# Will this change to a Trainium2 kernel pass its check?

The kernel runs 3 model parts in a row (opt350, modernb, gemma1b) on the 8 cores of one Trainium2 chip. It is written with Tile and Bass and kept as a source tree under src/, which a build step joins into one file. The check builds it, runs it in the instruction-level simulator with the race detector on, and compares the outputs with a reference. The source before the change passes.

## The change

~~~diff
--- a/src/common/arena.py
+++ b/src/common/arena.py
@@ -17,7 +17,7 @@
 class Arena:
     def __init__(self, nc):
         self.nc = nc
-        self.placed = {}
+        self.placed, self.bytes, self.exposed = {}, {}, []
         self.duos = [nc.alloc_psum_tensor(f"duo{i}", [128, 1024], F32) for i in range(4)]
     def place(self, name, span, at, shape, dtype=BF):
         first, room = SPANS[span]
@@ -27,7 +27,15 @@
         assert at % 32 == 0 and at + size <= room, (name, at, size, room)
         t = self.nc.alloc_sbuf_tensor_at(name, list(shape), dtype, offset=first + at)
         self.placed[name] = t
+        self.bytes[t.name] = (first + at, first + at + size)
         return t
+    def expose(self, *tensors):
+        self.exposed += [self.bytes[t.name] for t in tensors]
+    def private(self, t):
+        if t.name not in self.bytes:
+            return True
+        lo, hi = self.bytes[t.name]
+        return all(hi <= a or b <= lo for a, b in self.exposed)
     def tensors(self):
         return [*self.placed.values(), *self.duos]
 
--- a/src/common/rings.py
+++ b/src/common/rings.py
@@ -11,6 +11,12 @@
         return i, self.duos[i]
     def give(self, i, *marks):
         self.credit[i] = marks
+class Side:
+    def __init__(self, duo):
+        self.duo, self.credit = duo, []
+    def take(self, pe):
+        pe.see(*self.credit)
+        return self.duo
 def as_bf16(duo):
     return duo.bitcast(BF)
 
--- a/src/common/section.py
+++ b/src/common/section.py
@@ -8,7 +8,10 @@
     def close(self, tensors):
         self.closer.eng.wait_ge(*self.closer.last()).then_inc(self.cx.fin, 1)
         self.count += 1
-        self.done[(self.cx.fin, self.count)] = [t[:] for t in tensors]
+        return self.set(self.count, tensors)
+    def set(self, count, tensors):
+        self.done[(self.cx.fin, count)] = [t[:] for t in tensors]
+        return count
     def free(self, marks, *tensors):
         self.closer.see(*marks)
         self.close(tensors)
@@ -19,12 +22,15 @@
     before = {i.name for i in nc.all_instructions()}
     state = Open(cx, closer)
     with cx.tc.tile_critical(name=name, done=state.done):
+        entered = state.close([])
         yield state
         for lane in cx.lanes:
             if lane is not closer and lane.n:
                 closer.see(lane.last())
         seen = names_in(i for i in nc.all_instructions() if i.name not in before)
         early = {ap.tensor.name for aps in state.done.values() for ap in aps}
-        state.close([t for t in cx.mem.tensors() if t.name in seen - early])
+        late = [t for t in cx.mem.tensors() if t.name in seen - early]
+        state.set(entered, [t for t in late if cx.mem.private(t)])
+        state.close([t for t in late if not cx.mem.private(t)])
     cx.in_order()
 
--- a/src/gemma1b/plan.py
+++ b/src/gemma1b/plan.py
@@ -68,6 +68,7 @@
     t.y2T = small("y2T", [128, KT, TOK], bf)
     t.y2 = small("y2", [TOK, D], bf)
     assert at <= 26176, at
+    m.expose(t.rows, t.x2, t.x2all, t.part_out, t.parts, t.y2)
     return t
 def cache(cx, name, s, tile):
     return (tile, cx.ins[f"gemma1b_{name}_past"][s, 0, :, :].rearrange("(p b) e -> p b e", b=BLK))
--- a/src/modernb/layer.py
+++ b/src/modernb/layer.py
@@ -20,7 +20,8 @@
         cx.read_pids(cx.act)
         r, duo = cx.ring.take(cx.pe)
         cx.ring.give(r, bands.finish(cx, m, m.edge, m.built, m.tables, duo))
-        cx.marks["vcols"] = turn_vectors(cx, cx.later_vec, cx.side.duo, N_FIRST, N_ROWS)
+        cx.marks["vcols"] = turn_vectors(cx, cx.later_vec, cx.side.take(cx.pe), N_FIRST, N_ROWS)
+        cx.side.credit = [cx.marks["vcols"]]
 def slots(cx, m):
     with section(cx, "modernb_slots"):
         bands.clear_slots(cx, m)
--- a/src/modernb/plan.py
+++ b/src/modernb/plan.py
@@ -56,6 +56,7 @@
     t.y1T = m.place("m_y1T", "act", 2560, [128, KT, 16])
     t.rows = m.place("m_rows", "act", 29728, [16, D])
     t.yT = m.place("m_yT", "act", 29152, [128, KT, OWN])
+    m.expose(*t.kv, t.first, t.last, t.mine, t.rows, t.y1)
     return t
 def rows(cx, t, names):
     return {n: (getattr(t, n)[:], cx.ins[f"modernb_w_{n[1:]}"][:, :].rearrange("(j p) n -> p j n", p=128)) for n in names}
--- a/src/opt350/layer.py
+++ b/src/opt350/layer.py
@@ -35,7 +35,7 @@
         r, acc = t.open
         marks = out_projection(cx, t, t.w, acc)
         loads()
-        warm(cx, 6, cx.side.duo)
+        warm(cx, 6, cx.side.take(cx.pe))
         s, duo = cx.ring.take(cx.pe)
         t.x1 = first_norm(cx, t, acc, marks, duo)
         cx.ring.give(r, t.scaled[0], t.scaled[1])
--- a/src/opt350/plan.py
+++ b/src/opt350/plan.py
@@ -39,6 +39,7 @@
     t.part_in = [[m.place(f"o_part_in{h}{d}", "act", 23552 + 768 * (3 * h + d), [128, 4, OWN]) for d in range(3)]
                  for h in (0, 1)]
     t.tmp = m.place("o_tmp", "act", 3584, [OWN, D], F32)
+    m.expose(t.mixT, t.heads, t.x1T, t.x1P, t.y0, *t.part_out[0], *t.part_out[1], *t.part_in[0], *t.part_in[1])
     return t
 def qkv_loads(cx, t):
     ins = cx.ins
--- a/src/schedule.py
+++ b/src/schedule.py
@@ -1,8 +1,8 @@
-from types import SimpleNamespace
 from src.common import exchange
 from src.common.arena import F32
 from src.common.consts import build_consts32, place_consts
 from src.common.core import Core
+from src.common.rings import Side
 from src.common.section import section
 from src.gemma1b import layer as gemma
 from src.gemma1b import plan as gemma_plan
@@ -20,12 +20,13 @@
 def run(tc, ins, outs):
     nc = tc.nc
     cx = Core(tc, ins, outs)
-    cx.side = SimpleNamespace(duo=cx.duos[3], credit=[])
+    cx.side = Side(cx.duos[3])
     cx.stat = cx.mem.place("stat", "const", 7168, [128, 64], F32)
     place_consts(cx)
     t, m, g = opt_plan.place(cx), modernb_plan.place(cx), gemma_plan.place(cx)
     y0_in = cx.mem.place("y0_in", "west", 0, [96, 7, 1024])
     y1_in = cx.mem.place("y1_in", "west", 0, [48, 7, 768])
+    cx.mem.expose(y0_in, y1_in)
     acc = cx.duos[3]
     flat = lambda x: x[:, :, :].rearrange("p a c -> p (a c)")
     with exchange.alltoall(cx, t.heads[:], t.mixT[:], "R p (S c) -> S p R c"):
~~~

## Review

The diff changes section() so that tensors in private bytes are handed over by a count set at the section's entry. What does src/common/section.py show of the order of the closer, the done table and the critical block before the change?

~~~text
$ cat -n src/common/section.py | sed -n '1,40p'
1	from contextlib import contextmanager
2	def names_in(instructions):
3	    aps = [getattr(a, "bass_ap", None) for i in instructions for a in (*i.ins, *i.outs)]
4	    return {ap.tensor.name for ap in aps if ap is not None}
5	class Open:
6	    def __init__(self, cx, closer):
7	        self.cx, self.closer, self.done, self.count = cx, closer, {}, 0
8	    def close(self, tensors):
9	        self.closer.eng.wait_ge(*self.closer.last()).then_inc(self.cx.fin, 1)
10	        self.count += 1
11	        self.done[(self.cx.fin, self.count)] = [t[:] for t in tensors]
12	    def free(self, marks, *tensors):
13	        self.closer.see(*marks)
14	        self.close(tensors)
15	@contextmanager
16	def section(cx, name, closer=None):
17	    nc, closer = cx.nc, closer or cx.pool
18	    cx.in_order()
19	    before = {i.name for i in nc.all_instructions()}
20	    state = Open(cx, closer)
21	    with cx.tc.tile_critical(name=name, done=state.done):
22	        yield state
23	        for lane in cx.lanes:
24	            if lane is not closer and lane.n:
25	                closer.see(lane.last())
26	        seen = names_in(i for i in nc.all_instructions() if i.name not in before)
27	        early = {ap.tensor.name for aps in state.done.values() for ap in aps}
28	        state.close([t for t in cx.mem.tensors() if t.name in seen - early])
29	    cx.in_order()
~~~

section.py lines 8 to 11 show close() waiting on closer.last() and then incrementing cx.fin; with the change, section() also calls it once before it yields to the body. From the names section, side, last and fin in the diff: where do sections open, which use the side duo, and where are last, fin, and in_order defined?

~~~text
$ grep -rnE 'section\(|\.side|def (last|see|in_order|mark|reset)|\.fin\b|class |\.free\(|ahead|duos\[|ring\.take' src
src/opt350/layer.py:4:from src.common.ahead import warm
src/opt350/layer.py:31:    t.open = cx.ring.take(cx.pe)
src/opt350/layer.py:34:    with section(cx, "opt350_project"):
src/opt350/layer.py:38:        warm(cx, 6, cx.side.duo)
src/opt350/layer.py:39:        s, duo = cx.ring.take(cx.pe)
src/opt350/layer.py:44:    with section(cx, "opt350_up_own", cx.sp):
src/opt350/layer.py:48:    with section(cx, "opt350_peers") as body:
src/opt350/layer.py:53:        body.free([t.up_free], t.wup)
src/opt350/layer.py:55:    with section(cx, "opt350_peers_rest"):
src/opt350/layer.py:58:    acc = cx.duos[3]
src/opt350/layer.py:59:    with section(cx, "opt350_down_own") as body:
src/opt350/layer.py:64:        body.free([t.down_free], t.wdown)
src/opt350/probs.py:13:        r, duo = ring.take(pe)
src/opt350/attention.py:9:    acc = (cx.duos[3][:, 512:1024], cx.duos[3][:, 0:512])
src/opt350/attention.py:11:    cx.marks["vcols"] = turn_vectors(cx, t.vec, cx.side.duo, 0, N_FIRST)
src/opt350/attention.py:12:    cx.side.credit = [cx.marks["vcols"]]
src/opt350/attention.py:44:    r, duo = cx.ring.take(cx.pe)
src/opt350/ffn.py:14:        r, duo = ring.take(pe)
src/opt350/ffn.py:49:        r, duo = ring.take(pe)
src/opt350/scores.py:14:    r, duo = ring.take(pe)
src/opt350/scores.py:43:    pe, act, side = cx.pe, cx.act, cx.side
src/opt350/qkv.py:8:    i, duo = ring.take(pe)
src/opt350/qkv.py:26:    i, duo = ring.take(pe)
src/opt350/qkv.py:38:    i, duo = ring.take(pe)
src/gemma1b/layer.py:4:from src.common.ahead import load_table
src/gemma1b/layer.py:18:    with section(cx, "gemma1b_projections"):
src/gemma1b/layer.py:22:    with section(cx, "gemma1b_keys0", cx.sp):
src/gemma1b/layer.py:25:    with section(cx, "gemma1b_loads"):
src/gemma1b/layer.py:34:    with section(cx, "gemma1b_keys1"):
src/gemma1b/layer.py:39:    with section(cx, "gemma1b_attention"):
src/gemma1b/layer.py:41:        r, duo = cx.ring.take(cx.pe)
src/gemma1b/layer.py:55:    with section(cx, "gemma1b_mlp"):
src/gemma1b/layer.py:56:        r, duo = cx.ring.take(cx.pe)
src/gemma1b/layer.py:61:def last(cx, g):
src/gemma1b/layer.py:62:    with section(cx, "gemma1b_finish"):
src/gemma1b/mlp.py:21:    r, duo = ring.take(pe)
src/gemma1b/mlp.py:35:    r, duo = ring.take(pe)
src/gemma1b/project.py:9:    r, duo = ring.take(pe)
src/gemma1b/enter.py:24:    r, duo = ring.take(pe)
src/gemma1b/finish.py:10:    r, duo = ring.take(pe)
(93 lines in all)
~~~

The result showed sections with closers Pool or cx.sp and several uses of the side duo, but not the definitions of last, see, in_order and fin. From cx in section.py and Core in schedule.py: in which lines of src/common do these lie?

~~~text
$ grep -rnE 'def |class |fin\b' src/common/core.py
5:class Core:
6:    def __init__(self, tc, ins, outs):
15:        self.fin = tc.alloc_semaphore("fin")
24:    def in_order(self):
26:    def read_pids(self, *lanes):
~~~

The diff changes two uses of the side duo in opt350/layer.py line 38 and modernb/layer.py line 23. What stands around the warm call in src/opt350/layer.py, and how does the section order lie there?

~~~text
$ cat -n src/opt350/layer.py | sed -n '10,75p'
10	from src.opt350.project import first_norm, open_projection, out_projection
11	from src.opt350.second_norm import rest as norm_rest
12	from src.opt350.second_norm import second_norm
13	def begin(cx, t):
14	    cx.read_pids(cx.dve)
15	    t.loaded = cx.stream.run(plan.qkv_loads(cx, t))
16	    cx.stream.limit, cx.stream.size = FULL
17	    t.w = cx.stream.run({**plan.small_loads(cx, t), **plan.out_load(cx, t), **plan.up_loads(cx, t, 0, 1)})
18	    cx.later_vec = load_vectors(cx, cx.sp, LATER_VECTORS)
19	    t.w.update(cx.stream.run({**plan.up_loads(cx, t, 1, 2), **plan.down_loads(cx, t)}))
20	    build_consts(cx)
21	    t.masks = build_masks(cx, t)
22	    t.w["xown"] = plan.load_own(cx, t)
23	    t.vec = load_vectors(cx, cx.act, FIRST_VECTORS)
24	    dve = cx.dve
25	    dve.tick(dve.eng.memset(t.shift[:], 0.0))
26	    t.ones = dve.tick(dve.eng.memset(t.v[:, :, :, 64:65], 1.0))
27	def heads(cx, t):
28	    warm(cx, 10)
29	    attention(cx, t)
30	def open_project(cx, t):
31	    t.open = cx.ring.take(cx.pe)
32	    open_projection(cx, t, t.w, t.open[1])
33	def project(cx, t, loads):
34	    with section(cx, "opt350_project"):
35	        r, acc = t.open
36	        marks = out_projection(cx, t, t.w, acc)
37	        loads()
38	        warm(cx, 6, cx.side.duo)
39	        s, duo = cx.ring.take(cx.pe)
40	        t.x1 = first_norm(cx, t, acc, marks, duo)
41	        cx.ring.give(r, t.scaled[0], t.scaled[1])
42	        cx.ring.give(s, *t.x1)
43	def up_own(cx, t):
44	    with section(cx, "opt350_up_own", cx.sp):
45	        cx.pe.see(*t.x1)
46	        t.hid_own = hidden(cx, t, t.w, t.x1T[:], 0, 1, [])
47	def peers(cx, t, loads):
48	    with section(cx, "opt350_peers") as body:
49	        t.hid_peers = hidden(cx, t, t.w, t.x1P[:].rearrange("p d j c -> p j d c"), 1, 3, [])
50	        t.up_free = cx.pe.last()
51	        down_turned(cx, t, t.w, 0, t.hid_peers)
52	        loads()
53	        body.free([t.up_free], t.wup)
54	def peers_rest(cx, t):
55	    with section(cx, "opt350_peers_rest"):
56	        down_turned(cx, t, t.w, 1, t.hid_peers)
57	def down_own(cx, t):
58	    acc = cx.duos[3]
59	    with section(cx, "opt350_down_own") as body:
60	        own_base(cx, t, acc, t.w)
61	        down(cx, t, t.w, acc, t.hid_own)
62	        marks = add_peers(cx, t, acc)
63	        t.down_free = cx.pe.last()
64	        body.free([t.down_free], t.wdown)
65	        warm(cx, 24)
66	        second_norm(cx, t, acc, marks)
67	def rest(cx, t):
68	    norm_rest(cx, t)
~~~

opt350/layer.py line 38 warms the side duo before ring.take, and core.py line 15 allocates fin and line 24 begins in_order. From those and the schedule.py hunks: which work runs between the sections, inside or outside them, and what order do run() and its exchanges give?

~~~text
$ cat -n src/schedule.py | sed -n '1,80p'
1	from types import SimpleNamespace
2	from src.common import exchange
3	from src.common.arena import F32
4	from src.common.consts import build_consts32, place_consts
5	from src.common.core import Core
6	from src.common.section import section
7	from src.gemma1b import layer as gemma
8	from src.gemma1b import plan as gemma_plan
9	from src.modernb import layer as modernb
10	from src.modernb import plan as modernb_plan
11	from src.opt350 import layer as opt
12	from src.opt350 import plan as opt_plan
13	def store(cx, out, own, slots, rows, lo, hi):
14	    nc = cx.nc
15	    nc.sync.dma_start(out=out[lo:hi, :], in_=own[lo:hi, :])
16	    theirs = out[rows:8 * rows, :].rearrange("(r p) f -> p r f", p=rows)[lo:hi]
17	    nc.sync.dma_start(out=theirs, in_=slots[lo:hi], cond=cx.sp.pid == 0)
18	def to_zero_rows(cx, slots, src, lo, hi, long=False):
19	    return exchange.to_zero(cx, [slots[lo:hi, r, :] for r in range(7)], src[lo:hi, :], long=long)
20	def run(tc, ins, outs):
21	    nc = tc.nc
22	    cx = Core(tc, ins, outs)
23	    cx.side = SimpleNamespace(duo=cx.duos[3], credit=[])
24	    cx.stat = cx.mem.place("stat", "const", 7168, [128, 64], F32)
25	    place_consts(cx)
26	    t, m, g = opt_plan.place(cx), modernb_plan.place(cx), gemma_plan.place(cx)
27	    y0_in = cx.mem.place("y0_in", "west", 0, [96, 7, 1024])
28	    y1_in = cx.mem.place("y1_in", "west", 0, [48, 7, 768])
29	    acc = cx.duos[3]
30	    flat = lambda x: x[:, :, :].rearrange("p a c -> p (a c)")
31	    with exchange.alltoall(cx, t.heads[:], t.mixT[:], "R p (S c) -> S p R c"):
32	        with section(cx, "opt350_heads"):
33	            opt.begin(cx, t)
34	            modernb.begin(cx, m)
35	            build_consts32(cx)
36	            opt.heads(cx, t)
37	    tokens = [[flat(t.x1P[:, d, 4 * h:4 * h + 4, :]) for d in range(3)] for h in (0, 1)]
38	    with exchange.four(cx, tokens[0] + tokens[1]) as peers:
39	        modernb.constants(cx, m, lambda: opt.open_project(cx, t))
40	        opt.project(cx, t, lambda: modernb.weights(cx, m, 1, [t.heads_in]))
41	        for h in (0, 1):
42	            peers.send(tokens[h], [flat(t.x1T[:, 4 * h:4 * h + 4, :])] * 3, h == 1)
43	    with exchange.four(cx, [flat(x) for half in t.part_in for x in half]) as peers:
44	        opt.up_own(cx, t)
45	        opt.peers(cx, t, lambda: (modernb.weights(cx, m, 2, [t.started]), gemma.key_weights(cx, g, t)))
46	        peers.send([flat(x) for x in t.part_in[0]], [flat(x) for x in t.part_out[0]], False)
47	        opt.peers_rest(cx, t)
48	        peers.send([flat(x) for x in t.part_in[1]], [flat(x) for x in t.part_out[1]], True)
49	        modernb.slots(cx, m)
50	    pieces = lambda x: [flat(x[:, 6 * h:6 * h + 6, :]) for h in (0, 1)]
51	    links = {-2: ([flat(m.kv[0])], [flat(m.last)]), -1: (pieces(m.kv[1]), pieces(m.mine)),
52	             1: (pieces(m.kv[2]), pieces(m.mine)), 2: ([flat(m.kv[3])], [flat(m.first)])}
53	    with exchange.neighbours(cx, links):
54	        opt.down_own(cx, t)
55	        gemma.first_weights(cx, g, t)
56	        modernb.keys(cx, m, t.y0, t.y0_marks, lambda: opt.rest(cx, t))
57	    with to_zero_rows(cx, y0_in, t.y0, 0, 48):
58	        modernb.queries(cx, m)
59	        gemma.turn_first(cx, g, t)
60	        modernb.windows(cx, m, acc)
61	    modernb.attention(cx, m, acc)
62	    gemma.attention_weights(cx, g, m)
63	    store(cx, outs[0], t.y0, y0_in, 96, 0, 48)
64	    with exchange.alltoall(cx, g.rows[:], m.rows[:], "R (S t) c -> S (R t) c"):
65	        modernb.feed(cx, m, acc)
66	    with to_zero_rows(cx, y1_in, m.y1, 0, 48):
67	        modernb.out(cx, m, acc)
68	        gemma.turn_second(cx, g)
69	    x2 = g.x2[:].rearrange("p j c -> p (j c)")
70	    with exchange.gather(cx, g.x2all[:].rearrange("p r j c -> p r (j c)"), x2, "R p c -> S p R c"):
71	        gemma.attention(cx, g, m)
72	    store(cx, outs[1], m.y1, y1_in, 48, 0, 48)
73	    with exchange.to_zero(cx, [g.parts[:, r, :] for r in range(7)], g.part_out[:]):
74	        gemma.feed(cx, g)
75	    with to_zero_rows(cx, y0_in, t.y0, 48, 96, long=True):
76	        pass
77	    store(cx, outs[0], t.y0, y0_in, 96, 48, 96)
78	    gemma.last(cx, g)
79	    nc.sync.dma_start(out=outs[2][:, :], in_=g.y2[:])
~~~

schedule.py lines 31 to 41 place opt350_heads first, then modernb.constants and opt.project inside the four exchange. modernb/layer.py hunk 20 changes the side duo there. What in modernb/layer.py is read in constants that an earlier section wrote, and which waits are on those lines?

~~~text
$ cat -n src/modernb/layer.py | sed -n '1,72p'
1	from concourse import mybir
2	from src.common.consts import N_FIRST, N_ROWS, turn_vectors
3	from src.common.section import section
4	from src.common.ahead import load_table
5	from src.modernb import bands, mlp, plan, qkv, scores, window
6	from src.modernb.enter import enter
7	from src.modernb.mix import mix
8	from src.modernb.probs import close_probs, open_probs
9	from src.modernb.project import add_heads, open_sum, second_norm
10	Gelu = mybir.ActivationFunctionType.Gelu_apprx_tanh
11	def begin(cx, m):
12	    m.w.update(cx.stream.run(plan.loads(cx, m, 0)))
13	    m.edge = cx.mem.place("m_edge", "act", 30 * 1024, [128, 512])
14	    m.tables = bands.load_turns(cx, m)
15	    m.built = bands.build(cx, m, m.edge)
16	    cx.dve.tick(cx.dve.eng.memset(m.v[:, :, :, 64:65], 1.0))
17	def constants(cx, m, first):
18	    with section(cx, "modernb_constants", cx.sp):
19	        first()
20	        cx.read_pids(cx.act)
21	        r, duo = cx.ring.take(cx.pe)
22	        cx.ring.give(r, bands.finish(cx, m, m.edge, m.built, m.tables, duo))
23	        cx.marks["vcols"] = turn_vectors(cx, cx.later_vec, cx.side.duo, N_FIRST, N_ROWS)
24	def slots(cx, m):
25	    with section(cx, "modernb_slots"):
26	        bands.clear_slots(cx, m)
27	def weights(cx, m, batch, after):
28	    m.w.update(cx.stream.run(plan.loads(cx, m, batch), after=after))
29	def keys(cx, m, y0, ready, meanwhile):
30	    with section(cx, "modernb_keys"):
31	        r, duo = cx.ring.take(cx.pe)
32	        mark = enter(cx, m, y0, ready, duo)
33	        cx.ring.give(r, mark, m.xT_mark)
34	        meanwhile()
35	        qkv.keys_values(cx, m, m.w, [mark], [])
36	def queries(cx, m):
37	    with section(cx, "modernb_queries", cx.sp):
38	        cx.read_pids(cx.sp)
39	        m.q_mark = qkv.queries(cx, m, m.w)
40	def windows(cx, m, acc):
41	    with section(cx, "modernb_windows", cx.sp):
42	        m.pad = cx.pool.tick(cx.pool.eng.memset(m.pT[:, 1152:1216], 0.0))
43	        m.opened = scores.open_scores(cx, m, [])
44	        open_sum(cx, m, acc, [])
45	        m.kv_free = [window.cut(cx, cx.dve, m, 0, 6), window.cut(cx, cx.act, m, 6, 6)]
46	def attention(cx, m, acc):
47	    with section(cx, "modernb_attention") as body:
48	        scores.close_scores(cx, m, m.opened, [m.kv_free[0], m.q_mark])
49	        scores.lower(cx, m)
50	        v = window.values(cx, m, [m.kv_free[1]])
51	        probs = open_probs(cx, m, [])
52	        aug = scores.shift(cx, m)
53	        p = close_probs(cx, m, probs, aug)
54	        load_table(cx, Gelu)
55	        mixT = mix(cx, m, [*p, *v, m.pad])
56	        m.heads_free = add_heads(cx, m, m.w, acc, [mixT])
57	        m.h2_mark = second_norm(cx, m, acc, m.heads_free)
58	        body.free([m.heads_free], m.wo)
59	def feed(cx, m, acc):
60	    with section(cx, "modernb_mlp") as body:
61	        hid = mlp.gate_up(cx, m, m.w, [m.h2_mark])
62	        m.up_free = cx.pe.last()
63	        body.free([m.up_free], m.wgate, m.wup)
64	        mlp.down(cx, m, m.w, acc, hid)
65	def out(cx, m, acc):
66	    with section(cx, "modernb_out"):
67	        mlp.turn_out(cx, m, [mlp.keep(cx, m, acc)])
~~~

For the tiles listed at the entry count, the kernel itself now has to order the body's accesses against later sections. From turn_vectors and warm in the printed layers: where do src/common files read constants, and which definitions carry a see or a wait?

~~~text
$ grep -rnE 'def |see\(|wait_ge|tick\(|credit|marks\[' src/common
src/common/turn.py:4:def affine_out(lane, cx, out, src, gain, bias=None):
src/common/turn.py:7:        return lane.tick(lane.eng.activation(out, src, Identity, scale=gain, **kw))
src/common/turn.py:9:        return lane.tick(lane.eng.tensor_scalar_mul(out, src, gain))
src/common/turn.py:10:    return lane.tick(lane.eng.tensor_scalar(out, src, gain, bias, op0=ALU.mult, op1=ALU.add))
src/common/turn.py:11:def turn_rows(cx, bank, rows, tiles, n, right, ready):
src/common/turn.py:13:    pe.see(*ready)
src/common/turn.py:16:    return pe.tick(last)
src/common/norm.py:5:    def __init__(self, tile, rows, chunks, at=0):
src/common/norm.py:12:def row_stats(cx, st, parts, eps):
src/common/norm.py:15:        dve.see(mark)
src/common/norm.py:16:        dve.tick(dve.eng.bn_stats(st.word[c], src))
src/common/norm.py:17:    dve.see(dve.last())
src/common/norm.py:19:    pool.see(dve.tick(dve.eng.tensor_scalar_add(st.var, st.var, eps)))
src/common/norm.py:21:    return rstd, pool.tick(pool.eng.tensor_scalar(st.off, st.mean, st.rstd, -1.0, op0=ALU.mult, op1=ALU.mult))
src/common/norm.py:22:def scale_rows(lane, cx, out, src, st, ready):
src/common/norm.py:23:    lane.see(*ready)
src/common/norm.py:25:        return lane.tick(lane.eng.activation(out, src, Identity, bias=st.off, scale=st.rstd))
src/common/norm.py:26:    return lane.tick(lane.eng.tensor_scalar(out, src, st.mean, st.rstd, op0=ALU.subtract, op1=ALU.mult))
src/common/norm.py:27:def affine_rows(cx, out, tmp, src, st, gain, bias, ready):
src/common/norm.py:29:    dve.see(*ready)
src/common/norm.py:31:    return dve.tick(dve.eng.scalar_tensor_tensor(out, tmp, st.rstd, bias, op0=ALU.mult, op1=ALU.add))
src/common/section.py:2:def names_in(instructions):
src/common/section.py:6:    def __init__(self, cx, closer):
src/common/section.py:8:    def close(self, tensors):
src/common/section.py:9:        self.closer.eng.wait_ge(*self.closer.last()).then_inc(self.cx.fin, 1)
src/common/section.py:12:    def free(self, marks, *tensors):
src/common/section.py:13:        self.closer.see(*marks)
src/common/section.py:16:def section(cx, name, closer=None):
src/common/section.py:25:                closer.see(lane.last())
src/common/arena.py:18:    def __init__(self, nc):
src/common/arena.py:22:    def place(self, name, span, at, shape, dtype=BF):
src/common/arena.py:31:    def tensors(self):
src/common/colnorm.py:4:def sum_tiles(cx, bank, src, ready):
src/common/colnorm.py:6:    pe.see(*ready)
src/common/colnorm.py:10:    return pe.tick(last)
src/common/colnorm.py:11:def sum_down(cx, cell, src, ones, ready):
src/common/colnorm.py:13:    pe.see(*ready)
src/common/colnorm.py:17:    return pe.tick(last)
src/common/colnorm.py:18:def spread_power(cx, t, n, cell, wide, count, eps, ready):
src/common/colnorm.py:20:    dve.see(*ready)
(120 lines in all)
~~~

modernb/layer.py lines 17 to 23 show turn_vectors on the side duo in the constants section, and the src/common list was cut, so last and see are open still. opt350/attention.py lines 9 to 12 use duos[3] twice: who reads that duo in opt350_heads after the vcols mark?

~~~text
$ cat -n src/opt350/attention.py | sed -n '1,60p'
1	from src.common.consts import N_FIRST, turn_vectors
2	from src.opt350.mix import normalize, turn_mix, weigh
3	from src.opt350.probs import exponents
4	from src.opt350.qkv import project, turn_pair
5	from src.opt350.scores import lower, score, shift
6	def attention(cx, t):
7	    t.turned, t.qk, t.values = [], [], []
8	    t.low, t.augmented, t.weights, t.peaks = {}, {}, {}, {}
9	    acc = (cx.duos[3][:, 512:1024], cx.duos[3][:, 0:512])
10	    turn_pair(cx, t, 0)
11	    cx.marks["vcols"] = turn_vectors(cx, t.vec, cx.side.duo, 0, N_FIRST)
12	    cx.side.credit = [cx.marks["vcols"]]
13	    project(cx, t, 0)
14	    turn_pair(cx, t, 1)
15	    cx.pe.see(t.ones)
16	    first_pass(cx, t, 0)
17	    first_pass(cx, t, 1)
18	    project(cx, t, 1)
19	    turn_pair(cx, t, 2)
20	    shift(cx, t, 0)
21	    first_pass(cx, t, 2)
22	    shift(cx, t, 1)
23	    first_pass(cx, t, 3)
24	    exponents(cx, t, 0)
25	    exponents(cx, t, 1)
26	    project(cx, t, 2)
27	    t.east_free = cx.pe.last()
28	    score(cx, t, "4a")
29	    score(cx, t, "5a")
30	    shift(cx, t, 2)
31	    exponents(cx, t, 2)
32	    score(cx, t, "4b", "5b")
33	    lower(cx, t, 4)
34	    lower(cx, t, 5)
35	    shift(cx, t, 3)
36	    exponents(cx, t, 3)
37	    shift(cx, t, 4)
38	    exponents(cx, t, 4)
39	    for i in (0, 1, 2):
40	        full = weigh(cx, t, i, acc[0])
41	    first = normalize(cx, t, 0, acc[0], full)
42	    shift(cx, t, 5)
43	    exponents(cx, t, 5)
44	    r, duo = cx.ring.take(cx.pe)
45	    cx.pe.see(t.augmented[5])
46	    full = weigh(cx, t, 3, acc[1])
47	    full = weigh(cx, t, 4, acc[1])
48	    turn_mix(cx, t, 0, duo, [first])
49	    full = weigh(cx, t, 5, acc[1])
50	    second = normalize(cx, t, 1, acc[1], full)
51	    cx.ring.give(r, turn_mix(cx, t, 1, duo, [second]))
52	def first_pass(cx, t, i):
53	    score(cx, t, i)
54	    lower(cx, t, i)
~~~

attention.py lines 50 and 51 hand the mark named second from normalize on acc[1] to turn_mix, so PE likely sees it. turn_vectors, called on lines 9 to 12 of this file and modernb/layer.py line 23, and imported from consts: what does it read, write and see, and how are vectors loaded?

~~~text
$ cat -n src/common/consts.py | sed -n '14,90p'
14	    cx.spare = m.place("spare", "const", 7424, [1, 16], F32)
15	    cx.mhalf = m.place("mhalf", "const", 9760, [128, 48], F32)
16	    return [cx.ident, cx.ones, cx.ident32, cx.ones32, cx.odd, cx.vrows, cx.mhalf]
17	def diagonal(cx, t, rows, cols, step=1, first=0):
18	    pool = cx.pool
19	    pool.do(pool.eng.memset(t[:], 0.0))
20	    return pool.tick(pool.eng.affine_select(
21	        t[0:rows, 0:cols], t[0:rows, 0:cols], pattern=[[-step, cols]], compare_op=ALU.not_equal,
22	        fill=1.0, base=-first, channel_multiplier=1))
23	def build_consts(cx):
24	    pool = cx.pool
25	    cx.marks["ident"] = diagonal(cx, cx.ident, 128, 128)
26	    cx.marks["ones"] = pool.tick(pool.eng.memset(cx.ones[:], 1.0))
27	    pool.tick(pool.eng.memset(cx.mhalf[:], -0.5))
28	    cx.marks["odd"] = diagonal(cx, cx.odd, 96, 48, step=2, first=1)
29	def build_consts32(cx):
30	    pool = cx.pool
31	    cx.marks["ident32"] = diagonal(cx, cx.ident32, 128, 128)
32	    cx.marks["ones32"] = pool.tick(pool.eng.memset(cx.ones32[:], 1.0))
33	def numbered(*sizes):
34	    out, first = [], 0
35	    for name, n in sizes:
36	        out.append((name, first, n))
37	        first += n
38	    return out
39	VECTORS = numbered(
40	    ("opt350_b_q", 1), ("opt350_b_k", 1), ("opt350_b_v", 1), ("opt350_g_a", 8), ("opt350_b_a", 8), ("opt350_b_up", 8),
41	    ("modernb_g_a", 6), ("modernb_g_m", 6),
42	    ("gemma1b_g_a", 9), ("gemma1b_g_a2", 9), ("gemma1b_g_m", 9), ("gemma1b_g_m2", 9),
43	    ("gemma1b_g_qn", 2), ("gemma1b_g_kn", 2), ("gemma1b_cos", 1), ("gemma1b_sin", 1),
44	)
45	FIRST_VECTORS, LATER_VECTORS = VECTORS[:6], VECTORS[6:]
46	N_FIRST, N_ROWS = LATER_VECTORS[0][1], VECTORS[-1][1] + VECTORS[-1][2]
47	ROW = {name: (first, n) for name, first, n in VECTORS}
48	def column(cx, name, i=0):
49	    first, n = ROW[name]
50	    assert i < n
51	    return cx.vcols[:, first + i:first + i + 1]
52	def columns(cx, name):
53	    first, n = ROW[name]
54	    return cx.vcols[:, first:first + n]
55	def load_vectors(cx, lane, vectors):
56	    sem = cx.vec_sem[lane is cx.act]
57	    for name, first, n in vectors:
58	        src = cx.ins[name]
59	        flat = src[:, :].flatten() if len(src.shape) == 2 else src[:]
60	        lane.eng.dma_start(out=cx.vrows[first:first + n, :], in_=flat.rearrange("(r f) -> r f", f=128)).then_inc(sem, 16)
61	    return (sem, 16 * len(vectors))
62	def turn_vectors(cx, loaded, duo, first, end):
63	    pe, dve = cx.pe, cx.dve
64	    pe.see(loaded, cx.marks["ident"])
65	    bank = duo[:, 0:64].bitcast(BF)[:, 0:end]
66	    full = pe.tick(pe.eng.transpose(bank, cx.vrows[0:end, :], cx.ident[0:end, 0:end]))
67	    dve.see(full)
68	    return dve.tick(dve.eng.tensor_copy(cx.vcols[:, first:end], bank[:, first:end]))
~~~

consts.py lines 62 to 68 show PE waiting on the load and the ident mark, then DVE copying into vcols. The sharper question from section.py line 9 and the closers cx.pool and cx.sp: can entry increments of fin by two lanes overtake each other, or does core.py's in_order, named in section.py, order them?

~~~text
$ cat -n src/common/core.py | sed -n '1,50p'
1	from src.common.arena import Arena
2	from src.common.lanes import Lane
3	from src.common.rings import DuoRing
4	from src.common.stream import Stream
5	class Core:
6	    def __init__(self, tc, ins, outs):
7	        nc = tc.nc
8	        self.tc, self.nc, self.ins, self.outs = tc, nc, ins, outs
9	        self.pe = Lane(tc, nc.tensor, "pe")
10	        self.act = Lane(tc, nc.scalar, "act")
11	        self.dve = Lane(tc, nc.vector, "dve")
12	        self.pool = Lane(tc, nc.gpsimd, "pool")
13	        self.sp = Lane(tc, nc.sync, "sp")
14	        self.lanes = (self.pe, self.act, self.dve, self.pool, self.sp)
15	        self.fin = tc.alloc_semaphore("fin")
16	        self.mem = Arena(nc)
17	        self.duos = self.mem.duos
18	        self.stream = Stream(tc, self.sp)
19	        self.ring = DuoRing(self.duos[:3])
20	        self.marks = {}
21	        self.vec_sem = [tc.alloc_semaphore("vec_sp"), tc.alloc_semaphore("vec_act")]
22	        self.own_sem = tc.alloc_semaphore("own")
23	        self.turn_sem = tc.alloc_semaphore("turn")
24	    def in_order(self):
25	        self.tc.no_sync_barrier()
26	    def read_pids(self, *lanes):
27	        for lane in lanes:
28	            lane.pid = lane.eng.partition_id()
~~~

core.py lines 24 and 25 show in_order as a barrier whose name says no sync, so those lines did not show an order of increments between lanes. From done and tile_critical in section.py: how does the library treat counts of one done semaphore across critical blocks and closers?

~~~text
$ grep -rnE 'done(=|\[|`| semaphore)|tile_critical.*done|done.*(count|wait|semaphore|critical)' docs
(library or docs, not printed)
~~~

The grep pointed to docs/trainium-docs/programming-models/02-tile.md, lines 135 to 160, where values of a done key are counted from the section entry and sections may share a semaphore; an order between lanes is not yet shown. Do these lines say who must order increments of a shared semaphore, and what a finished tile no longer waits for?

~~~text
$ cat -n docs/trainium-docs/programming-models/02-tile.md | sed -n '133,168p'
(library or docs, not printed)
~~~

Line 157 of 02-tile.md bears on the question: where a body waits with wait_ge for a semaphore listed in done=, Tile raises the value by what that semaphore had counted when the section began; and an increment of fin, which is listed and comes from this core's own engines, is held back while the section before has not reached its full count. Lane order on fin is closed. Marks inside gemma, mlp.py and stream, plus the body of warm, were not read and stay open. Does the run agree with a pass?

## Verdict

1. section() now increments fin at entry and lists there the tensors outside the exposed bytes, except those that body.free has listed; Tile's edge waits for them no longer cover the body, so the kernel's own order, such as marks, must. Before, they waited for the last close (section.py lines 23 to 28).
2. fin: closers are Pool or cx.sp. By 02-tile.md line 157, an increment of fin, which is listed in done= and incremented by this core's own engines, is held back while the section before has not reached its full count. This closes the mixed count, and limits overlap likely to neighbouring sections.
3. Side duo, the heaviest risk: turn_vectors ends in a DVE read of duos[3] (consts.py line 68), and warm in opt350_project (opt350/layer.py line 38) likely overwrites it. The edge wait guarded that; now Side.take makes PE see the vcols mark, credited in modernb/layer.py. Closed.
4. Heads to constants: normalize reads acc[1] of the same duo; its mark second goes to turn_mix (attention.py lines 50, 51) before PE reaches turn_vectors. PE also sees the load and ident (consts.py line 64). Likely closed; turn_mix was not read.
5. Up_own sees t.x1; modernb attention gets kv_free, q_mark and m.pad; feed gets h2_mark. These handovers carry marks.
6. Open: bodies in gemma, stream.run's ordering on reused bytes, keep in modernb_out without a passed mark, and whether the exposed list is complete. Exchanged and stored tiles in schedule.py lines 31 to 79 match the expose calls. Weighed as small, so it likely passes.

Forecast: passes.

## The check

~~~text
tile_stack_opt350_modernb_gemma1b.py: 50 modules, 2094 lines
Relative error of output 0 in the simulator: 3.932e-03
Relative error of output 1 in the simulator: 6.187e-03
Relative error of output 2 in the simulator: 8.921e-03
1 passed
~~~

## What the pass rests on

The check passed on all three outputs, which agrees with a pass but shows no cause. The strongest guard found is the vcols credit of the side duo. From the import of warm in opt350/layer.py line 4: which bytes of the duo does warm write, and with which engine and waits?

~~~text
$ cat -n src/common/ahead.py | sed -n '1,30p'
1	def warm(cx, n, duo=None):
2	    pe = cx.pe
3	    pe.see(cx.marks["ones"])
4	    duo = duo or cx.ring.take(pe)[1]
5	    rhs = cx.ones[:].unsqueeze(1).to_broadcast([128, 4, 128])
6	    for _ in range(n):
7	        last = pe.eng.matmul(duo[:, 0:512], lhsT=cx.ones[:], rhs=rhs, start=True, stop=True)
8	    return pe.tick(last)
9	def load_table(cx, function):
10	    act = cx.act
11	    act.see(cx.marks["ones"])
12	    act.tick(act.eng.activation(cx.spare[0:1, 0:1], cx.ones[0:1, 0:1], function))
~~~

Also from opt350/layer.py lines 32 and 36: before warm, PE runs out_projection and, in the section ahead, open_projection. Do these lines in src/opt350/project.py make PE see any DVE mark later than vcols, which would cover the credit by another path?

~~~text
$ cat -n src/opt350/project.py | sed -n '1,50p'
1	from src.common.consts import column
2	from src.common.norm import Stats, row_stats, scale_rows
3	from src.common.turn import affine_out, turn_rows
4	from src.opt350.config import EPS, KT, OWN
5	def add_row(cx, t, acc, i, ready):
6	    pe = cx.pe
7	    pe.see(*ready)
8	    for n in (0, 1):
9	        cut = slice(n * 512, (n + 1) * 512)
10	        pe.eng.matmul(acc[0:OWN, cut], lhsT=cx.ones[OWN:OWN + 1, 0:OWN], rhs=t.gm[OWN:OWN + 1, i, cut], start=True, stop=False)
11	def open_projection(cx, t, w, acc):
12	    pe = cx.pe
13	    add_row(cx, t, acc, 0, [w["rows0"], cx.marks["ones"]])
14	    pe.see(w["xown"])
15	    for n in (0, 1):
16	        cut = slice(n * 512, (n + 1) * 512)
17	        pe.eng.matmul(acc[0:OWN, cut], lhsT=cx.ident[0:OWN, 0:OWN], rhs=t.xown[:, cut], start=False, stop=False)
18	def out_projection(cx, t, w, acc):
19	    pe = cx.pe
20	    pe.see(w["wo"])
21	    marks = []
22	    for n in (0, 1):
23	        cut = slice(n * 512, (n + 1) * 512)
24	        for s in range(KT):
25	            last = pe.eng.matmul(acc[0:OWN, cut], lhsT=t.heads[:, s, :], rhs=t.wo[:, s, cut], start=False, stop=s == KT - 1)
26	            if n == s == 0:
27	                t.heads_in = pe.tick(last)
28	        marks.append(pe.tick(last))
29	    return marks
30	def first_norm(cx, t, acc, marks, duo):
31	    st = Stats(cx.stat, OWN, 2)
32	    halves = [acc[0:OWN, 0:512], acc[0:OWN, 512:1024]]
33	    rstd, off = row_stats(cx, st, list(zip(halves, marks)), EPS)
34	    a = scale_rows(cx.act, cx, t.xn[:, 0:512], halves[0], st, [off])
35	    b = scale_rows(cx.dve, cx, t.xn[:, 512:1024], halves[1], st, [rstd])
36	    out, t.scaled = [], (a, b)
37	    for lane, first, n, at in ((cx.dve, 0, 5, 0), (cx.act, 5, 3, 512)):
38	        bank = duo[:, at:at + n * OWN]
39	        full = turn_rows(cx, bank, lambda j: t.xn[:, (first + j) * 128:(first + j + 1) * 128], n, OWN,
40	                         cx.ident[0:OWN, 0:OWN], [a, b])
41	        lane.see(full)
42	        for j in range(n):
43	            gain, bias = column(cx, "opt350_g_a", first + j), column(cx, "opt350_b_a", first + j)
44	            out.append(affine_out(lane, cx, t.x1T[:, first + j, :], bank[:, j * OWN:(j + 1) * OWN], gain, bias))
45	    return out
~~~

In ahead.py lines 2 to 8, warm makes PE see the ones mark and write duo[:, 0:512]; the bank of consts.py line 65 lies within columns 0:64 of it. The printed project.py lines show no see of vcols before warm. Does the run report a race once the side credit is not seen there?

The credit seen by Side.take before warm in opt350_project guards the DVE tensor_copy of consts.py line 68, which reads bytes within columns 0:64 of duos[3] at the end of modernb_constants. The duos are private, so duo3 is now listed at the entry count of modernb_constants, which does not cover that read. Without the credit, PE's matmuls in warm write duo[:, 0:512] with no wait for that DVE read, and the race detector should report a RaceCondition between the PE write and the DVE read.

~~~diff
--- a/src/opt350/layer.py
+++ b/src/opt350/layer.py
@@ -35,7 +35,7 @@
         r, acc = t.open
         marks = out_projection(cx, t, t.w, acc)
         loads()
-        warm(cx, 6, cx.side.take(cx.pe))
+        warm(cx, 6, cx.side.duo)
         s, duo = cx.ring.take(cx.pe)
         t.x1 = first_norm(cx, t, acc, marks, duo)
         cx.ring.give(r, t.scaled[0], t.scaled[1])
~~~

data race: the detector likely names RaceCondition on duo3, between the PE matmul of warm in opt350_project and the DVE tensor_copy of turn_vectors in modernb_constants.

~~~text
tile_stack_opt350_modernb_gemma1b.py: 50 modules, 2094 lines
E   concourse.bass_interp.WorkerRaceCondition: Worker process crashed during simulation: 1 (exit code 1), 2 (exit code 1), 3 (exit code 1), 4 (exit code 1), 5 (exit code 1), 6 (exit code 1), 7 (exit code 1), 8 (exit code 1)
E   Worker 1 raised bass_rust.PsumBankConflict: PSUM bank conflict (core 0): PE WRITE(duo3) and the earlier DVE READ(duo3) both use PSUM bank 6, partitions 0-31, and nothing orders them: the earlier instruction is DVE instruction #41 and engine PE is only synchronized with DVE instructions through #37. Two engines may not access one 2048-byte PSUM bank within the same 32-partition quadrant at the same time, reads included and whether or not their bytes overlap (here partitions 0-127 on DVE and 0-127 on PE): the bank is one single-ported RAM per partition and the hardware does not arbitrate. On trn2 the NEFF runs to completion and NRT reports TRAINIUM_NC_ERROR_TYPE_PSUM_COLLISION (NRT_EXEC_COMPLETED_WITH_ERR, code 1004), a colliding read can return corrupted data and a colliding Activation or DVE write is mostly dropped; measured for every pairing of a PE write, an Activation read or write and a DVE read or write in one block, clean across quadrants and across banks. Order the two with a semaphore wait, or put them on different banks. (neuron-cc's scheduler fences such pairs, in a pas
E   Prior Instruction I-958 : DVE TensorCopy wait:S[pe]>=49 out=[dt.float32@timed_kernel/vcols_101_set+27:[[128, 128], [1, 54]]] in=[dt.bfloat16@duo3_set+27:[[2048, 128], [1, 54]]]  update:S[dve]++1 layer=timed_kernel
E   Current Instruction I-999 :  PE Matmult out=[dt.float32@duo3_set:[[1024, 128], [1, 512]]] in=[dt.bfloat16@timed_kernel/ones_96_set:[[128, 128], [0, 4], [1, 128]], dt.bfloat16@timed_kernel/ones_96_set:[[128, 128], [1, 128]]] start_tensor_calc=True stop_tensor_calc=True tile_size=(128, 128) tile_position=(0, 0)  layer=timed_kernel
E   Prior READ AP: PhysicalAccessPattern(ap=[[2048, 128], [1, 54]], offset=27, dtype=dt.bfloat16, dynamic_ap_info=None, memref='duo3', memsetref='duo3_set', shape_register=None, bass_ap=None)
E   Current WRITE AP: PhysicalAccessPattern(ap=[[1024, 128], [1, 512]], offset=0, dtype=dt.float32, dynamic_ap_info=None, memref='duo3', memsetref='duo3_set', shape_register=None, bass_ap=None)
E   Prior Instruction Traceback:
E     File "test_sim_stack_opt350_modernb_gemma1b.py", line 1161, in test_tile_stack_opt350_modernb_gemma1b
E       _rtest()
E     File "test_sim_stack_opt350_modernb_gemma1b.py", line 867, in test_tile_stack_opt350_modernb_gemma1b
E       _ret = tile_stack_opt350_modernb_gemma1b_kernel(tc, ins, outs)
E     File "src/main.py:8, in tile_stack_opt350_modernb_gemma1b_kernel
E       schedule__run(tc, ins, outs)
E     File "src/schedule.py:40, in schedule__run
E       modernb_layer__constants(cx, m, lambda: opt350_layer__open_project(cx, t))
E     File "src/modernb/layer.py:23, in modernb_layer__constants
E       cx.marks["vcols"] = common_consts__turn_vectors(cx, cx.later_vec, cx.side.take(cx.pe), common_consts__N_FIRST, common_consts__N_ROWS)
E     File "src/common/consts.py:68, in common_consts__turn_vectors
E       return dve.tick(dve.eng.tensor_copy(cx.vcols[:, first:end], bank[:, first:end]))
E   Current Instruction Traceback:
E     File "test_sim_stack_opt350_modernb_gemma1b.py", line 1161, in test_tile_stack_opt350_modernb_gemma1b
E       _rtest()
E     File "test_sim_stack_opt350_modernb_gemma1b.py", line 867, in test_tile_stack_opt350_modernb_gemma1b
E       _ret = tile_stack_opt350_modernb_gemma1b_kernel(tc, ins, outs)
E     File "src/main.py:8, in tile_stack_opt350_modernb_gemma1b_kernel
E       schedule__run(tc, ins, outs)
E     File "src/schedule.py:41, in schedule__run
E       opt350_layer__project(cx, t, lambda: modernb_layer__weights(cx, m, 1, [t.heads_in]))
E     File "src/opt350/layer.py:38, in opt350_layer__project
E       common_ahead__warm(cx, 6, cx.side.duo)
E     File "src/common/ahead.py:7, in common_ahead__warm
E       last = pe.eng.matmul(duo[:, 0:512], lhsT=cx.ones[:], rhs=rhs, start=True, stop=True)
E   (The other workers' errors are in this exception's `raised`, and on stderr.)
1 failed
~~~

## Why

In opt350_project, warm makes PE write columns 0:512 of duo3, in the PSUM bank that the DVE tensor_copy of turn_vectors (src/common/consts.py, line 68) reads in modernb_constants. The change lists duo3 at that section's entry count of fin, which does not cover the read, and Side.take makes PE see the vcols mark. The changed kernel passed; without the take before warm, all 8 workers crashed. This isolates the guard for this pair only; the runs do not isolate the other handovers.

The forecast for that try named a RaceCondition. Worker 1 raised PsumBankConflict: PE write against DVE read in bank 6, the read being DVE instruction #41 and PE synchronized through #37.

For this pair, the kernel passed with duo3 listed at the section's closing count or with vcols seen before warm, and failed with neither.

Read before the verdict: src/common/section.py:1-40, src/opt350/layer.py:10-75, src/schedule.py:1-80, src/modernb/layer.py:1-72, src/opt350/attention.py:1-60, src/common/consts.py:14-90, src/common/core.py:1-50, docs/trainium-docs/programming-models/02-tile.md:133-168.
